# Will this change to a Trainium2 kernel pass its check?

The kernel runs 3 model parts in a row (whispd, granmoe, helium) on the 8 cores of one Trainium2 chip. It is written with Tile and Bass and kept as a source tree under src/, which a build step joins into one file. The check builds it, runs it in the instruction-level simulator with the race detector on, and compares the outputs with a reference. The source before the change passes.

## The change

~~~diff
--- a/src/common/stream.py
+++ b/src/common/stream.py
@@ -1,7 +1,7 @@
 RING = 8
 class Load:
-    def __init__(self, name, dst, src, after=(), ahead=RING):
-        self.name, self.dst, self.src, self.after, self.ahead = name, dst, src, after, ahead
+    def __init__(self, name, dst, src, after=()):
+        self.name, self.dst, self.src, self.after, self.ahead, self.gap = name, dst, src, after, RING, 0
 def slot(k, i):
     return k.sem(f"stream.{i % RING}")
 def complete(k, engine, i):
@@ -14,6 +14,8 @@
             if before >= 0:
                 complete(k, k.sp, before)
         k.sp.dma_start(out=load.dst, in_=load.src).then_inc(slot(k, i), 16)
+        for _ in range(load.gap):
+            k.sp.nop()
 def need(k, engine, index, name):
     complete(k, engine, index[name])
 
--- a/src/granmoe/experts.py
+++ b/src/granmoe/experts.py
@@ -55,11 +55,11 @@
     hidden(k, 0)
     for e in range(1, EXPERTS):
         products(k, e, ORDERS[e][:4], index)
-        if e < 3:
-            fold.matrix(k, e + 1, 0, index)
-        turned(k, e - 1)
-        if e < 3:
-            fold.matrix(k, e + 1, 1, index)
+        for m in (0, 1):
+            if m == 1:
+                turned(k, e - 1)
+            if e == 1:
+                fold.matrix(k, 3, m, index)
         products(k, e, ORDERS[e][4:], index)
         hidden(k, e)
         down(k, e - 1, index)
--- a/src/pace.py
+++ b/src/pace.py
@@ -1,17 +1,11 @@
 STEPS = (
-    ("wco.0", 5, ()),
-    ("wco.3", 3, ()),
-    ("wup.0", 8, (("kv.vals", 6),)),
-    ("wu0.4", 3, ()),
-    ("wd0.2", 8, (("cross.mix_t", 1),)),
-    ("wu1.4", 3, ()),
-    ("wd1.2", 8, (("mlp.part", 2),)),
-    ("wg2.0", 8, (("hand.act", 1), ("hand.dve", 1))),
+    ("wco.0", 5, 3),
+    ("wg0.0", 5, 8),
+    ("k_cache.0", 8, 0),
 )
 def set(loads):
-    steps, ahead = {name: (n, after) for name, n, after in STEPS}, loads[0].ahead
+    steps, (ahead, gap) = {name: (n, gap) for name, n, gap in STEPS}, (loads[0].ahead, 0)
     for load in loads:
-        ahead, after = steps.pop(load.name, (ahead, ()))
-        load.ahead, load.after = ahead, (*after, *load.after)
+        load.ahead, load.gap = ahead, gap = steps.pop(load.name, (ahead, gap))
     assert not steps, steps
 
--- a/src/schedule.py
+++ b/src/schedule.py
@@ -117,8 +117,9 @@
     tables.logs(k)
     mlp.down(k, index)
     handover.scatter(k)
+    fold.expert(k, 1, index)
     handover.emit(k)
-    fold.expert(k, 1, index)
+    fold.expert(k, 2, index)
 def granmoe(k, index):
     cache.zeros(k)
     exchange.blank_elsewhere(k, k.t.y0_rest, k.t.y1, k.t.y2)
~~~

## Review

The diff drops the after tuples in src/pace.py and adds nop gaps in src/common/stream.py. This look opens the issuing loop of stream.py to ask how ahead, after and the slot semaphores gate each load.

~~~text
$ cat -n src/common/stream.py | sed -n '1,40p'
1	RING = 8
2	class Load:
3	    def __init__(self, name, dst, src, after=(), ahead=RING):
4	        self.name, self.dst, self.src, self.after, self.ahead = name, dst, src, after, ahead
5	def slot(k, i):
6	    return k.sem(f"stream.{i % RING}")
7	def complete(k, engine, i):
8	    engine.wait_ge(slot(k, i), 16 * (i // RING + 1))
9	def issue(k, loads, first=0, end=None):
10	    for i, load in list(enumerate(loads))[first:end]:
11	        for name, count in load.after:
12	            k.sp.wait_ge(k.sem(name), count)
13	        for before in sorted({i - load.ahead, i - RING}):
14	            if before >= 0:
15	                complete(k, k.sp, before)
16	        k.sp.dma_start(out=load.dst, in_=load.src).then_inc(slot(k, i), 16)
17	def need(k, engine, index, name):
18	    complete(k, engine, index[name])
~~~

stream.py lines 9-16 gate each load on its after pairs and on loads i-ahead and i-8. The diff removes the ahead parameter of Load, so this look asks where Load is constructed, with which after or ahead, and where pace and issue are used.

~~~text
$ grep -rnE 'Load\(|ahead|pace|stream\.(issue|need)|\.after|after=|issue\(' src
src/pace.py:12:    steps, ahead = {name: (n, after) for name, n, after in STEPS}, loads[0].ahead
src/pace.py:14:        ahead, after = steps.pop(load.name, (ahead, ()))
src/pace.py:15:        load.ahead, load.after = ahead, (*after, *load.after)
src/schedule.py:1:from src import pace
src/schedule.py:15:    pace.set(every)
src/schedule.py:23:    stream.issue(k, every, 0, 1)
src/schedule.py:25:    stream.issue(k, every, 1)
src/common/arena.py:2:from types import SimpleNamespace
src/common/arena.py:21:    t = SimpleNamespace()
src/common/stream.py:3:    def __init__(self, name, dst, src, after=(), ahead=RING):
src/common/stream.py:4:        self.name, self.dst, self.src, self.after, self.ahead = name, dst, src, after, ahead
src/common/stream.py:9:def issue(k, loads, first=0, end=None):
src/common/stream.py:11:        for name, count in load.after:
src/common/stream.py:13:        for before in sorted({i - load.ahead, i - RING}):
src/common/context.py:1:from types import SimpleNamespace
src/common/context.py:17:        self.at = SimpleNamespace(
src/whispd/loads.py:24:    return [Load(f"{dst}.{i}", w[:, n * i : n * i + n, :], src[:, n * i : n * i + n, :]) for i in range(pieces)]
src/whispd/loads.py:27:    mem = [Load(f"mem.{a}", k.t.mem[:, a:b, :], mem[:, a:b, :]) for a, b in ((0, 1), (1, 3), (3, 6))]
src/whispd/loads.py:29:    down = [Load(f"wdown.{m}", k.t.wdown[:, m, :], down[:, m, :]) for m in range(6)]
src/whispd/loads.py:31:        Load("x", k.t.x[0:96], k.ins["whispd_x"].rearrange("(p r) d -> r p d", p=2)),
src/granmoe/loads.py:16:                out += [Load(f"{short}{e}.{s + c}", dst[:, s + c : s + c + 2, :], rows[:, c : c + 2, :]) for c in range(0, n, 2)]
src/granmoe/loads.py:18:        out += [Load(f"wd{e}.{c}", dst[:, c, :], rows[:, c, :]) for c in range(4)]
src/helium/loads.py:15:        out += [Load(f"{name}_cache.{n}", dst[:, 8 * n : 8 * n + 8, :], src[:, 8 * n : 8 * n + 8, :], READ_OUT) for n in range(3)]
src/helium/loads.py:25:            out.append(Load(f"w{name}_h.{i}", dst[:, h, c : c + n, :], src[:, h, c : c + n, :], READ_OUT))
src/helium/loads.py:27:    out += [Load(f"woh.{i}", t.woh[:, 4 * i : 4 * i + 4, :], src[:, 4 * i : 4 * i + 4, :], after) for i in range(4)]
~~~

The grep shows no Load call passing ahead; after is passed positionally in src/helium/loads.py lines 15, 25 and 27. Calls to pace.set and stream.issue are in src/schedule.py lines 15-25. What is the load order, and what is the full engine program order there?

~~~text
$ cat -n src/schedule.py | sed -n '1,80p'
1	from src import pace
2	from src.common import consts, exchange, stream, tables, vectors, warm
3	from src.common.order import wait
4	from src.granmoe import combine, experts, fold
5	from src.granmoe import loads as granmoe_loads
6	from src.granmoe import tokens as granmoe_tokens
7	from src.helium import attend, cache, output
8	from src.helium import loads as helium_loads
9	from src.helium import qkv as helium_qkv
10	from src.helium import tokens as helium_tokens
11	from src.whispd import biases, cross_attn, cross_kv, cross_q, handover, loads, mlp, norms, out_proj, qkv, self_attn
12	NORM = 28
13	def emit(k):
14	    every = loads.weights(k) + granmoe_loads.weights(k) + helium_loads.caches(k) + helium_loads.weights(k)
15	    pace.set(every)
16	    index = {load.name: i for i, load in enumerate(every)}
17	    enter(k, every)
18	    whispd(k, index)
19	    granmoe(k, index)
20	    helium(k, index)
21	    settle(k)
22	def enter(k, every):
23	    stream.issue(k, every, 0, 1)
24	    vectors.fetch(k, k.sp, "gain", loads.group(k, "gain"))
25	    stream.issue(k, every, 1)
26	    tables.logs(k)
27	    k.locate()
28	    vectors.fetch(k, k.pool, "keys", loads.group(k, "keys"))
29	    consts.emit(k)
30	    consts.below_keys(k, 0, 3)
31	    vectors.fetch(k, k.pool, "values", loads.group(k, "values"))
32	    vectors.fetch(k, k.pool, "out", loads.below_x(k))
33	    exchange.meet(k)
34	    for name in ("cross", "mlp"):
35	        vectors.fetch(k, k.pool, name, loads.group(k, name))
36	    vectors.fetch(k, k.pool, "granmoe", granmoe_loads.vectors(k))
37	    vectors.fetch(k, k.pool, "helium", helium_loads.vectors(k))
38	def whispd(k, index):
39	    self_attention(k, index)
40	    cross_attention(k, index)
41	    feed_forward(k, index)
42	def self_attention(k, index):
43	    t = k.t
44	    wait(k, k.pe, ("consts.pool", 1), ("consts.dve", 2))
45	    warm.spin(k, 30, bank=3)
46	    norms.statistics(k, index)
47	    norms.normalize(k)
48	    cross_kv.turned(k, 0, index)
49	    cross_kv.lifted(k, 0)
50	    norms.first_gains(k)
51	    qkv.seed(k)
52	    biases.keys(k)
53	    norms.turn_in(k)
54	    cross_kv.product_keys(k, 0, index)
55	    cross_kv.keys_copied(k, 0)
56	    consts.below_keys(k, 3, 8)
57	    cross_kv.product_values(k, 0, index)
58	    cross_kv.values_copied(k, 0)
59	    qkv.queries(k, index)
60	    qkv.keys(k, index)
61	    cross_kv.turned(k, 1, index)
62	    cross_kv.lifted(k, 1)
63	    self_attn.scores(k)
64	    self_attn.maxima(k)
65	    consts.below_keys(k, 8, 12)
66	    qkv.values(k, index)
67	    self_attn.rows(k)
68	    biases.values(k)
69	    self_attn.shift(k)
70	    self_attn.mix(k)
71	    cross_kv.product_keys(k, 1, index)
72	    self_attn.turned(k)
73	    cross_kv.keys_copied(k, 1)
74	    out_proj.gather(k, "heads", t.mix_t, t.mix_all, ("self.dve", 7))
75	    source_tiles(k, index)
76	    out_proj.project(k, "heads", index, "wo", t.mix_all)
77	def source_tiles(k, index):
78	    for i in range(1, 6):
79	        if i < 5:
80	            cross_kv.turned(k, i + 1, index)
~~~

The grep pointed to lines 15, 25 and 27 of src/helium/loads.py as the Load calls that pass an after pair. Which semaphores and counts does READ_OUT name, and which destinations do those loads fill?

~~~text
$ cat -n src/helium/loads.py | sed -n '1,30p'
1	from src.common.stream import Load
2	READ_OUT = (("kv.pv", 6),)
3	READ_OUT2 = (("cq.pe", 1), ("heads2.pe", 2))
4	def vectors(k):
5	    t = k.t
6	    rows = [(t.hel_gain_in[:].rearrange("p (h c) -> p h c", h=2), k.ins["helium_g_a"].rearrange("(h p c) -> p h c", h=2, c=8))]
7	    for out, name in ((t.cos_in, "cos"), (t.sin_in, "sin")):
8	        src = k.ins["helium_" + name].rearrange("o i -> i o")
9	        rows += [(out[odd:128:2, :], src) for odd in (0, 1)]
10	    return rows
11	def caches(k):
12	    out = []
13	    for name in ("k", "v"):
14	        src, dst = k.ins[f"helium_{name}_past"].rearrange("b o s e -> s (b o) e"), getattr(k.t, name + "_cache")
15	        out += [Load(f"{name}_cache.{n}", dst[:, 8 * n : 8 * n + 8, :], src[:, 8 * n : 8 * n + 8, :], READ_OUT) for n in range(3)]
16	    return out
17	def weights(k):
18	    t, out = k.t, []
19	    for name, pieces in (("q", 4), ("k", 2), ("v", 2)):
20	        src = k.ins["helium_w_" + name].rearrange("(h p c) n -> p h c n", h=2, c=8)
21	        dst = getattr(t, f"w{name}_h")[:].rearrange("p (h c) n -> p h c n", h=2)
22	        n = 16 // pieces
23	        for i in range(pieces):
24	            h, c = divmod(n * i, 8)
25	            out.append(Load(f"w{name}_h.{i}", dst[:, h, c : c + n, :], src[:, h, c : c + n, :], READ_OUT))
26	    after, src = (*READ_OUT2, ("x2", 16)), k.ins["helium_w_o"].rearrange("(j p) n -> p j n", p=128)
27	    out += [Load(f"woh.{i}", t.woh[:, 4 * i : 4 * i + 4, :], src[:, 4 * i : 4 * i + 4, :], after) for i in range(4)]
28	    return out
~~~

schedule.py line 14 puts loads in the order whispd, granmoe, helium; helium loads keep their own after (kv.pv 6, but for woh three other pairs instead). The granmoe loads carry no after of their own, as the grep on Load showed. Where does each weight tensor lie, and what shares its bytes?

~~~text
$ grep -rnE . src/granmoe/plan.py
1:from src.common.arena import lay
2:from src.common.kinds import BF16, F32
3:from src.whispd import plan as before
4:EXPERTS, _ = lay("experts", 0, [(f"{n}{e}", [128, 4, 1024] if n == "wd" else [128, 8, 512], BF16) for e in range(4) for n in ("wg", "wu", "wd")])
5:CONSTS, CONSTS_END = lay("consts", before.CONSTS_END, [
6:    ("moe_gain_in", [128, 8], BF16),
7:    ("moe_gain", [128, 8], F32),
8:    ("gates", [128, 4], BF16),
9:    ("gated", [128, 4], F32),
10:    ("moe_squares", [128, 2], F32),
11:    ("moe_sum", [128, 1], F32),
12:    ("moe_rstd", [128, 1], F32),
13:])
14:LOW, LOW_END = lay("state", 0, [
15:    ("h_m", [128, 6, 128], BF16),
16:    ("eighth", [128, 1024], BF16),
17:    ("silu", [128, 2, 512], F32),
18:    ("hidden", [128, 2, 512], BF16),
19:    ("scratch", [128, 768], BF16),
20:])
21:assert LOW_END <= before.AT["keys_c"]
22:HIGH, HIGH_END = lay("state", before.AT["keys_c"], [
23:    ("hidden_t", [128, 2, 4, 128], BF16),
24:    ("part_m", [128, 1024], BF16),
25:    ("y1_own", [16, 1024], BF16),
26:])
27:assert HIGH_END <= before.AT["keys_c"] + 7680
28:FAR, FAR_END = lay("state", before.AT["values_c"], [
29:    ("y1_in", [128, 1024], BF16),
30:    ("y1", [128, 1024], BF16),
31:    ("x2_own", [3, 1024], BF16),
32:])
33:assert FAR_END <= before.AT["mem_t"] + 1536
34:FOLD, _ = lay("state", before.STATE_END, [("repeat", [128, 2, 512], BF16)])
35:PLACES = EXPERTS + CONSTS + LOW + HIGH + FAR + FOLD
~~~

schedule.py line 11 imports biases, mlp and others from src/whispd, and the grep showed the whispd loads at src/whispd/loads.py lines 24-31. How many loads precede wco.0 and in which order, so that index numbers can be computed?

~~~text
$ cat -n src/whispd/loads.py | sed -n '1,50p'
1	from src.common.stream import Load
2	from src.common.vectors import as_row, by_partition
3	from src.whispd import config as c
4	GAINS = {"g_a": c.GAIN_A, "b_a": c.BIAS_A, "g_c": c.GAIN_C, "b_c": c.BIAS_C, "g_m": c.GAIN_M, "b_m": c.BIAS_M}
5	ROWS = {"b_q": c.B_Q, "b_k": c.B_K, "b_v": c.B_V, "b_ck": c.B_CK, "b_cv": c.B_CV, "b_cq": c.B_CQ, "b_co": c.B_CO, "b_up": c.B_UP, "b_down": c.B_DOWN}
6	def vector(k, name):
7	    src = k.ins["whispd_" + name]
8	    if name in GAINS:
9	        return k.t.gains_in[:, GAINS[name] : GAINS[name] + 6], by_partition(src[:], 6)
10	    return k.t.rows[0:1, ROWS[name] : ROWS[name] + src.shape[0]], as_row(src[:])
11	GROUPS = {
12	    "gain": ("g_a", "b_a"),
13	    "keys": ("b_q", "b_ck", "b_k"),
14	    "values": ("b_cv", "b_v"),
15	    "cross": ("g_c", "b_c", "b_cq"),
16	    "mlp": ("b_co", "g_m", "b_m", "b_up", "b_down"),
17	}
18	def group(k, name):
19	    return [vector(k, v) for v in GROUPS[name]]
20	def below_x(k):
21	    return [(k.t.x[96:97, i, :], as_row(k.ins["whispd_b_o"][:])) for i in range(2)]
22	def _rows(k, dst, name, pieces=1):
23	    w, src, n = getattr(k.t, dst), k.ins["whispd_" + name].rearrange("(p c) n -> p c n", c=6), 6 // pieces
24	    return [Load(f"{dst}.{i}", w[:, n * i : n * i + n, :], src[:, n * i : n * i + n, :]) for i in range(pieces)]
25	def weights(k):
26	    mem = k.ins["whispd_mem"].rearrange("(p i) d -> p i d", p=128)
27	    mem = [Load(f"mem.{a}", k.t.mem[:, a:b, :], mem[:, a:b, :]) for a, b in ((0, 1), (1, 3), (3, 6))]
28	    down = k.ins["whispd_w_down"].rearrange("(m p) n -> p m n", p=128)
29	    down = [Load(f"wdown.{m}", k.t.wdown[:, m, :], down[:, m, :]) for m in range(6)]
30	    return [
31	        Load("x", k.t.x[0:96], k.ins["whispd_x"].rearrange("(p r) d -> r p d", p=2)),
32	        mem[0],
33	        *_rows(k, "wck", "w_ck"),
34	        *_rows(k, "wcv", "w_cv"),
35	        *_rows(k, "wq", "w_q"),
36	        *_rows(k, "wk", "w_k"),
37	        mem[1],
38	        *_rows(k, "wv", "w_v"),
39	        mem[2],
40	        *_rows(k, "wo", "w_o", 6),
41	        *_rows(k, "wcq", "w_cq"),
42	        *_rows(k, "wco", "w_co", 6),
43	        *_rows(k, "wup", "w_up", 6),
44	        *down,
45	    ]
~~~

granmoe/plan.py line 4 puts all twelve expert weights in area experts from 0; FOLD places repeat at STATE_END of whispd. The load order gives 9 loads from x to mem.3, before wo.0 at 9, wcq.0 at 15, wco.0 at 16. What does the helium plan put beside them?

~~~text
$ grep -rnE . src/helium/plan.py
1:from src.common.arena import lay
2:from src.common.kinds import BF16, F32
3:from src.granmoe import plan as before
4:from src.whispd import plan as whispd
5:STREAM, _ = lay("stream", 0, [
6:    ("wq_h", [128, 16, 256], BF16),
7:    ("wk_h", [128, 16, 128], BF16),
8:    ("wv_h", [128, 16, 128], BF16),
9:    ("k_cache", [128, 24, 128], BF16),
10:    ("v_cache", [128, 24, 128], BF16),
11:    ("woh", [128, 16, 256], BF16),
12:    ("keys_t", [128, 24, 130], BF16),
13:    ("q_sparse", [128, 1560], BF16),
14:    ("x2_in", [24, 1024], BF16),
15:    ("x2", [24, 1024], BF16),
16:    ("mix_ht", [128, 2, 24], BF16),
17:    ("mix_hall", [128, 16, 24], BF16),
18:    ("y_t", [128, 2, 24], BF16),
19:    ("y_own", [24, 256], BF16),
20:    ("y2", [24, 8, 256], BF16),
21:])
22:CONSTS, _ = lay("consts", before.CONSTS_END, [
23:    ("hel_gain_in", [128, 16], BF16),
24:    ("hel_gain", [128, 16], F32),
25:    ("cos_in", [128, 1], BF16),
26:    ("sin_in", [128, 1], BF16),
27:    ("turn_by", [128, 4], F32),
28:    ("turned_cos", [128, 128], BF16),
29:    ("turn_all", [128, 128], BF16),
30:])
31:LOW, LOW_END = lay("state", before.LOW_END, [
32:    ("h_h", [128, 16, 24], BF16),
33:    ("squares", [128, 192], BF16),
34:    ("hel_rstd", [128, 24], F32),
35:    ("qk_t", [128, 72], BF16),
36:    ("v_t", [128, 24], BF16),
37:    ("v_new", [24, 128], BF16),
38:    ("hel_max", [64, 1], F32),
39:    ("hel_sum", [64, 1], F32),
40:    ("weights", [64, 129], F32),
(48 lines in all)
~~~

granmoe/plan.py builds on CONSTS_END (line 5), AT (lines 21, 22, 27, 28 and 33) and STATE_END (line 34) of src/whispd/plan.py. The diff drops the waits before wup.0 on kv.vals and others: which whispd tiles share bytes with the expert weights, wup, wco or wdown?

~~~text
$ cat -n src/whispd/plan.py | sed -n '1,80p'
1	from src.common import plan as shared
2	from src.common.arena import lay
3	from src.common.kinds import BF16, F32
4	STREAM, _ = lay("stream", 0, [
5	    ("wq", [128, 6, 192], BF16),
6	    ("wk", [128, 6, 192], BF16),
7	    ("wv", [128, 6, 192], BF16),
8	    ("mem", [128, 6, 768], BF16),
9	    ("wck", [128, 6, 192], BF16),
10	    ("wcv", [128, 6, 192], BF16),
11	    ("wo", [128, 6, 768], BF16),
12	    ("wcq", [128, 6, 192], BF16),
13	    ("wco", [128, 6, 768], BF16),
14	    ("wup", [128, 6, 768], BF16),
15	    ("wdown", [128, 6, 768], BF16),
16	])
17	CONSTS, CONSTS_END = lay("consts", shared.END, [
18	    ("rows", [1, 3456], BF16),
19	    ("gains_in", [128, 36], BF16),
20	    ("gains", [128, 36], F32),
21	    ("k_bias", [128, 2, 3], F32),
22	    ("v_bias", [128, 2, 192], BF16),
23	])
24	STATE, STATE_END = lay("state", 0, [
25	    ("x", [97, 2, 768], BF16),
26	    ("xn", [96, 2, 768], BF16),
27	    ("h_t", [128, 6, 192], BF16),
28	    ("ln_stats", [96, 2, 2, 6], F32),
29	    ("ln_mean", [96, 2, 2], F32),
30	    ("ln_rstd", [96, 2], F32),
31	    ("ln_shift", [96, 1], F32),
32	    ("neg", [96, 3], BF16),
33	    ("neg9", [96, 9], F32),
34	    ("inverse", [96, 3], F32),
35	    ("queries", [128, 3, 96], BF16),
36	    ("keys", [128, 3, 192], BF16),
37	    ("values", [96, 2, 3, 65], BF16),
38	    ("probs", [96, 2, 288], BF16),
39	    ("mixed", [96, 192], BF16),
40	    ("mix_t", [32, 576], BF16),
41	    ("mix_all", [128, 6, 96], BF16),
42	    ("queries_c", [128, 3, 96], BF16),
43	    ("keys_c", [128, 12, 3, 128], BF16),
44	    ("values_c", [128, 12, 208], BF16),
45	    ("mem_t", [128, 2, 6, 128], BF16),
46	    ("mix_t2", [32, 576], BF16),
47	    ("mix_all2", [128, 6, 96], BF16),
48	    ("slices", [96, 768], BF16),
49	    ("y0", [128, 768], BF16),
50	])
51	AT = {name: at for name, _, _, _, at in STATE}
52	OVER_X, _ = lay("state", AT["x"], [("probs_c", [128, 3, 12, 96], BF16)])
53	OVER_PROBS, _ = lay("state", AT["x"], [("quarter_x", [96, 768], F32)])
54	OVER_KEYS, _ = lay("state", AT["keys_c"], [
55	    ("hid_t", [128, 6, 96], BF16),
56	    ("part", [96, 768], BF16),
57	])
58	OWN, OVER_END = lay("state", AT["keys_c"] + 7680, [("own", [24, 768], BF16)])
59	AT |= {name: at for name, _, _, _, at in OVER_KEYS}
60	assert OVER_END <= AT["values_c"]
61	OVER_MEM, _ = lay("state", AT["mem_t"] + 1536, [("y0_rest", [64, 768], BF16)])
62	PLACES = STREAM + CONSTS + STATE + OWN + OVER_MEM + OVER_X + OVER_PROBS + OVER_KEYS
~~~

schedule.py line 4 imports experts and fold from src/granmoe, and the diff moves fold.expert 2 before the experts and fold.matrix 3 into the pass e equal to 1. Which semaphores, counts and slots does fold use, and do they depend on the expert number?

~~~text
$ cat -n src/granmoe/fold.py | sed -n '1,60p'
1	from src.common.kinds import ADD, FN, MUL
2	from src.common.order import wait
3	from src.common.stream import need
4	from src.granmoe.loads import block
5	REPEAT = 6
6	def matrix(k, e, m, index):
7	    t, w = k.t, ("wg", "wu")[m]
8	    rows = getattr(t, f"{w}{e}")
9	    need(k, k.act, index, f"{w}{e}.{block(REPEAT)}")
10	    need(k, k.dve, index, f"{w}{e}.{block(0)}")
11	    for c in (0, 1):
12	        n = 4 * e + 2 * m + c
13	        gain = lambda slot: t.moe_gain[:, slot : slot + 1]
14	        wait(k, k.act, ("moe.fd", max(n - 1, 0)), ("moe.gain", 1))
15	        k.act.activation(out=t.repeat[:, n % 2, :], in_=rows[:, REPEAT + c, :], func=FN.Copy, scale=gain(REPEAT + c)).then_inc(k.sem("moe.fa"), 1)
16	        wait(k, k.dve, ("moe.fa", n + 1), ("moe.gain", 1))
17	        k.dve.scalar_tensor_tensor(out=rows[:, c, :], in0=rows[:, c, :], scalar=gain(c), in1=t.repeat[:, n % 2, :], op0=MUL, op1=ADD).then_inc(k.sem("moe.fd"), 1)
18	def expert(k, e, index):
19	    for m in (0, 1):
20	        matrix(k, e, m, index)
~~~

The experts hunk changes the order of fold.matrix and turned in src/granmoe/experts.py. How do products, turned, hidden and down wait on fold and on each other, and with which counts?

~~~text
$ cat -n src/granmoe/experts.py | sed -n '1,75p'
1	from src.common import exchange
2	from src.common.kinds import FN, MUL
3	from src.common.matmul import chain
4	from src.common.order import wait
5	from src.common.stream import need
6	from src.common.transpose import turn
7	from src.granmoe import fold, tokens
8	from src.granmoe.config import EXPERTS
9	from src.granmoe.loads import block
10	ORDERS = (tokens.ORDER, *((2, 3, 4, 5, 0, 1),) * (EXPERTS - 1))
11	def products(k, e, slots, index):
12	    t, ring, order = k.t, e % 2, ORDERS[e]
13	    seen = {(w, block(slot)) for w in ("wg", "wu") for slot in order[: order.index(slots[0])]}
14	    for slot in slots:
15	        if e == 0:
16	            wait(k, k.pe, ("mlp.act", 2), ("mlp.part", 2))
17	            tokens.ready(k, k.pe, slot)
18	        if slot == 0:
19	            wait(k, k.pe, ("moe.fd", 4 * e + 4))
20	        for w, bank, done, used in (("wg", 4, "moe.g", "moe.silu"), ("wu", 6, "moe.u", "moe.hid")):
21	            if slot == order[0] and e >= 2:
22	                wait(k, k.pe, (used, e - 1))
23	            if (w, block(slot)) not in seen:
24	                need(k, k.pe, index, f"{w}{e}.{block(slot)}")
25	                seen.add((w, block(slot)))
26	            last = k.pe.matmul(k.ps[bank + ring][:, :], lhsT=t.h_m[:, slot, :], rhs=getattr(t, f"{w}{e}")[:, slot, :], start=slot == order[0], stop=slot == order[-1], skip_group_check=True)
27	            if slot == order[-1]:
28	                last.then_inc(k.sem(done), 1)
29	def hidden(k, e):
30	    t, ring = k.t, e % 2
31	    wait(k, k.act, ("moe.g", e + 1), ("moe.hid", max(e - 1, 0)), ("moe.rs", 2))
32	    k.act.activation(out=t.silu[:, ring, :], in_=k.ps[4 + ring][:, :], func=FN.Silu, scale=t.moe_rstd[:, 0:1]).then_inc(k.sem("moe.silu"), 1)
33	    wait(k, k.dve, ("moe.u", e + 1), ("moe.silu", e + 1), ("moe.t", max(e - 1, 0)), ("moe.gated", 1))
34	    k.dve.scalar_tensor_tensor(out=t.hidden[:, ring, :], in0=k.ps[6 + ring][:, :], scalar=t.gated[:, e : e + 1], in1=t.silu[:, ring, :], op0=MUL, op1=MUL).then_inc(k.sem("moe.hid"), 1)
35	def turned(k, e):
36	    t, ring = k.t, e % 2
37	    wait(k, k.pe, ("moe.hid", e + 1), ("moe.hid_t", max(e - 1, 0)))
38	    turn(k.pe, [(k.pb[2 + ring][:, 128 * c : 128 * c + 128], t.hidden[:, ring, c:512:4]) for c in range(4)], t.ident).then_inc(k.sem("moe.t"), 1)
39	    wait(k, k.dve, ("moe.t", e + 1))
40	    if e == 0:
41	        exchange.left(k, k.dve, *((name, exchange.WITHIN) for name in ("slices", "heads", "heads2")))
42	    k.dve.tensor_copy(out=t.hidden_t[:, ring], in_=k.pb[2 + ring][:, 0:512].rearrange("f (c t) -> f c t", c=4)).then_inc(k.sem("moe.hid_t"), 1)
43	def down(k, e, index):
44	    t = k.t
45	    wait(k, k.pe, ("moe.hid_t", e + 1))
46	    for n in (0, 1):
47	        for c in range(4):
48	            if n == 0:
49	                need(k, k.pe, index, f"wd{e}.{c}")
50	            last = chain(k.pe, k.ps[n][:, :], [(t.hidden_t[:, e % 2, c, :], getattr(t, f"wd{e}")[:, c, 512 * n : 512 * n + 512])], opens=e == 0 and c == 0)
51	        if e == EXPERTS - 1:
52	            last.then_inc(k.sem("moe.y"), 1)
53	def emit(k, index):
54	    products(k, 0, ORDERS[0], index)
55	    hidden(k, 0)
56	    for e in range(1, EXPERTS):
57	        products(k, e, ORDERS[e][:4], index)
58	        if e < 3:
59	            fold.matrix(k, e + 1, 0, index)
60	        turned(k, e - 1)
61	        if e < 3:
62	            fold.matrix(k, e + 1, 1, index)
63	        products(k, e, ORDERS[e][4:], index)
64	        hidden(k, e)
65	        down(k, e - 1, index)
66	    turned(k, EXPERTS - 1)
67	    down(k, EXPERTS - 1, index)
~~~

Fold counts n = 4e+2m+c still rise in order, if expert 0 precedes. Layout sums: wo lies at stream 20736-29952, v_cache at 22528-28672, k_cache at 16384-22528. The caches keep the wait on kv.pv 6. Does out_proj.project of wo (line 76) come before or after the sixth kv.pv in source_tiles?

~~~text
$ cat -n src/schedule.py | sed -n '74,133p'
74	    out_proj.gather(k, "heads", t.mix_t, t.mix_all, ("self.dve", 7))
75	    source_tiles(k, index)
76	    out_proj.project(k, "heads", index, "wo", t.mix_all)
77	def source_tiles(k, index):
78	    for i in range(1, 6):
79	        if i < 5:
80	            cross_kv.turned(k, i + 1, index)
81	            cross_kv.lifted(k, i + 1)
82	        if i > 1:
83	            cross_kv.product_keys(k, i, index)
84	            cross_kv.keys_copied(k, i)
85	        cross_kv.product_values(k, i, index)
86	        cross_kv.values_copied(k, i)
87	        if i == 2:
88	            out_proj.seed_x(k, index)
89	        if i == 3:
90	            cross_kv.piece(k, 0)
91	            cross_q.seed(k)
92	            norms.other_gains(k)
93	    cross_kv.piece(k, 1)
94	def cross_attention(k, index):
95	    t = k.t
96	    wait(k, k.pe, ("kv.keys", 12))
97	    warm.spin(k, 24, bank=6)
98	    norms.before_cross(k)
99	    cross_q.emit(k, index)
100	    warm.spin(k, 8, bank=6)
101	    cross_attn.emit(k, lambda: out_proj.seed_bias(k))
102	    cross_attn.finish(k)
103	    out_proj.gather(k, "heads2", t.mix_t2, t.mix_all2, ("cross.mix_t", 1))
104	    mlp.seed(k)
105	    warm.spin(k, 36, bank=3)
106	    granmoe_tokens.gain(k)
107	    fold.expert(k, 0, index)
108	    consts.emit_folds(k)
109	    cache.rotation(k)
110	    out_proj.project(k, "heads2", index, "wco", t.mix_all2)
111	def feed_forward(k, index):
112	    warm.spin(k, NORM, bank=3)
113	    norms.before_mlp(k)
114	    tables.gelu(k)
115	    mlp.up(k, index)
116	    mlp.quarter(k)
117	    tables.logs(k)
118	    mlp.down(k, index)
119	    handover.scatter(k)
120	    handover.emit(k)
121	    fold.expert(k, 1, index)
122	def granmoe(k, index):
123	    cache.zeros(k)
124	    exchange.blank_elsewhere(k, k.t.y0_rest, k.t.y1, k.t.y2)
125	    granmoe_tokens.turned(k)
126	    granmoe_tokens.factor(k)
127	    tables.silu(k)
128	    granmoe_tokens.eighth(k)
129	    experts.emit(k, index)
130	    combine.part(k)
131	def helium(k, index):
132	    tables.logs(k)
133	    combine.scatter_helium(k)
~~~

Line 76 stands after source_tiles, whose last product_values and piece(k, 1) precede it, so wo may still be read past kv.pv 6. Who increments kv.pv, on which engine, what reads wo in project, and whether both lay calls for stream share one base?

~~~text
$ grep -rnE 'kv\.pv|"stream"|def (project|lay|product_values|piece|gather)|heads2?\.pe|\{name\}\.pe|getattr\((k\.)?t, (f"\{?w|w|name)|READ_OUT' src
src/common/arena.py:8:for _name, _size in (("stream", 59904), ("experts", 98304), ("consts", 12800), ("state", 41824)):
src/common/arena.py:12:def lay(region, start, rows):
src/common/exchange.py:8:def gather(k, name, out, src, pattern, **sizes):
src/whispd/cross_kv.py:22:    wait(k, k.act, ("kv.turned", i + 1), ("kv.pv", max(i - 1, 0)))
src/whispd/cross_kv.py:33:def product_values(k, i, index):
src/whispd/cross_kv.py:38:    chain(k.pe, k.ps[VALUES[i]][:, 0:192], [(mem_t[:, c, :], t.wcv[:, c, :]) for c in range(6)], opens=True).then_inc(k.sem("kv.pv"), 1)
src/whispd/cross_kv.py:43:    wait(k, k.act, ("kv.pv", i + 1))
src/whispd/cross_kv.py:46:def piece(k, n):
src/whispd/plan.py:4:STREAM, _ = lay("stream", 0, [
src/whispd/out_proj.py:18:def gather(k, name, src, out, after):
src/whispd/out_proj.py:21:def project(k, name, index, weights, mixed):
src/whispd/out_proj.py:22:    w = getattr(k.t, weights)
src/granmoe/experts.py:26:            last = k.pe.matmul(k.ps[bank + ring][:, :], lhsT=t.h_m[:, slot, :], rhs=getattr(t, f"{w}{e}")[:, slot, :], start=slot == order[0], stop=slot == order[-1], skip_group_check=True)
src/granmoe/experts.py:50:            last = chain(k.pe, k.ps[n][:, :], [(t.hidden_t[:, e % 2, c, :], getattr(t, f"wd{e}")[:, c, 512 * n : 512 * n + 512])], opens=e == 0 and c == 0)
src/granmoe/fold.py:8:    rows = getattr(t, f"{w}{e}")
src/granmoe/loads.py:17:        rows, dst = k.ins["granmoe_w_down"][e].rearrange("(p c) n -> p c n", c=4), getattr(k.t, f"wd{e}")
src/granmoe/combine.py:15:def gather_helium(k):
src/helium/plan.py:5:STREAM, _ = lay("stream", 0, [
src/helium/loads.py:2:READ_OUT = (("kv.pv", 6),)
src/helium/loads.py:3:READ_OUT2 = (("cq.pe", 1), ("heads2.pe", 2))
src/helium/loads.py:14:        src, dst = k.ins[f"helium_{name}_past"].rearrange("b o s e -> s (b o) e"), getattr(k.t, name + "_cache")
src/helium/loads.py:15:        out += [Load(f"{name}_cache.{n}", dst[:, 8 * n : 8 * n + 8, :], src[:, 8 * n : 8 * n + 8, :], READ_OUT) for n in range(3)]
src/helium/loads.py:21:        dst = getattr(t, f"w{name}_h")[:].rearrange("p (h c) n -> p h c n", h=2)
src/helium/loads.py:25:            out.append(Load(f"w{name}_h.{i}", dst[:, h, c : c + n, :], src[:, h, c : c + n, :], READ_OUT))
src/helium/loads.py:26:    after, src = (*READ_OUT2, ("x2", 16)), k.ins["helium_w_o"].rearrange("(j p) n -> p j n", p=128)
src/helium/qkv.py:13:def project(k, index):
~~~

The grep answered: src/whispd/cross_kv.py line 38 increments kv.pv on the PE queue at each product_values, arena.py line 8 lists one stream region, and project fetches its weight tile at out_proj.py line 22; its matmul lines were not shown. What does the check report for cache loads over wo?

## Verdict

1. The change drops the semaphore waits of src/pace.py (among them cross.mix_t 1, mlp.part 2, hand.act 1) and puts nops after loads; it also moves the folds of experts 2 and 3.
2. Folds: fold.py lines 12-17 count n = 4e+2m+c. The order 0, 1, 2, 3 remains, so the counts hold. The expert loads have no after pair and stand before the helium loads (schedule.py line 14), so a deadlock there is unlikely.
3. Expert weights lie in their own region (arena.py line 8, granmoe/plan.py line 4), so their early loading overwrites no whispd weight.
4. Stream region: by whispd/plan.py lines 5-11, wo takes bytes 20736-29952. By helium/plan.py lines 6-10, k_cache takes 16384-22528 and v_cache 22528-28672. k_cache.2 starts at 16384+4096 = 20480, so it and v_cache cover part of wo.
5. Before, the issuing queue waited for cross.mix_t 1 and mlp.part 2 ahead of the caches; both likely follow the product with wo.
6. Now the caches wait for kv.pv 6 and earlier loads. The sixth kv.pv comes from product_values at i = 5 (schedule.py line 85, cross_kv.py line 38), while out_proj.project with wo is emitted later, at line 76. Nops and load completions order no cache write after a read of wo.
7. woh reaches 36864, over wo, wcq and wco, but waits for cq.pe and heads2.pe (helium/loads.py line 3). The lines incrementing these were not read; this stays open and weighs less.
8. The risk that weighs most: the write of k_cache.2 and v_cache is unordered with the reads of wo, a data race.

Forecast: data race.

## The check

~~~text
tile_stack_whispd_granmoe_helium.py: 47 modules, 1657 lines
E   concourse.bass_interp.WorkerRaceCondition: Worker process crashed during simulation: 1 (exit code 1), 2 (exit code 1), 6 (exit code 1), 7 (exit code 1), 8 (exit code 1)
E   Worker 1 raised bass_rust.RaceCondition: Single-core race (core 0)
E   READ(timed_kernel/wo_111) without proper synchronization with prior op WRITE(timed_kernel/k_cache_186) that updates stream.4 to 176, but this READ only waited on stream.4 >= 32. The prior op is SDMA packets on HWDGE queue of SP (qSPDynamicHW) engines 0,1,2,3,4,5,6,7,8,9,10,11,12,13,14,15 (#86 on engine 0).
E   Prior Instruction I-891 :  SP DMACopy wait:S[stream.4]>=160 out=[dt.bfloat16@timed_kernel/k_cache_186_set+2048:[[3072, 128], [128, 8], [1, 128]]] in=[dt.bfloat16@helium_k_past_set+262144:[[128, 128], [16384, 8], [1, 128]]] queue=qSPDynamicHW mode=Copy oob_is_err=True cce_op=AluOpType.bypass single_packet=False ant_dge_precooked=True  update:S[stream.4]+=16 layer=timed_kernel
E   Current Instruction I-7122 :  PE Matmult wait:S[heads]>=32 out=[dt.float32@banks_set:[[4096, 96], [1, 512]]] in=[dt.bfloat16@timed_kernel/wo_111_set:[[4608, 128], [1, 512]], dt.bfloat16@timed_kernel/mix_all_137_set:[[576, 128], [1, 96]]] start_tensor_calc=False stop_tensor_calc=False tile_size=(128, 128) tile_position=(0, 0)  layer=timed_kernel
E   Prior WRITE AP: PhysicalAccessPattern(ap=[[3072, 128], [128, 8], [1, 128]], offset=2048, dtype=dt.bfloat16, dynamic_ap_info=None, memref='timed_kernel/k_cache_186', memsetref='timed_kernel/k_cache_186_set', shape_register=None, bass_ap=None)
E   Current READ AP: PhysicalAccessPattern(ap=[[4608, 128], [1, 512]], offset=0, dtype=dt.bfloat16, dynamic_ap_info=None, memref='timed_kernel/wo_111', memsetref='timed_kernel/wo_111_set', shape_register=None, bass_ap=None)
E   Shadow view of prior WRITE:504
E   Shadow view of current READ:523
E   Prior Instruction Traceback:
E     File "test_sim_stack_whispd_granmoe_helium.py", line 1161, in test_tile_stack_whispd_granmoe_helium
E       _rtest()
E     File "test_sim_stack_whispd_granmoe_helium.py", line 867, in test_tile_stack_whispd_granmoe_helium
E       _ret = tile_stack_whispd_granmoe_helium_kernel(tc, ins, outs)
E     File "src/main.py:19, in tile_stack_whispd_granmoe_helium_kernel
E       schedule__emit(k)
E     File "src/schedule.py:17, in schedule__emit
E       schedule__enter(k, every)
E     File "src/schedule.py:25, in schedule__enter
E       common_stream__issue(k, every, 1)
E     File "src/common/stream.py:16, in common_stream__issue
E       k.sp.dma_start(out=load.dst, in_=load.src).then_inc(common_stream__slot(k, i), 16)
E   Current Instruction Traceback:
E     File "test_sim_stack_whispd_granmoe_helium.py", line 1161, in test_tile_stack_whispd_granmoe_helium
E       _rtest()
E     File "test_sim_stack_whispd_granmoe_helium.py", line 867, in test_tile_stack_whispd_granmoe_helium
E       _ret = tile_stack_whispd_granmoe_helium_kernel(tc, ins, outs)
E     File "src/main.py:19, in tile_stack_whispd_granmoe_helium_kernel
E       schedule__emit(k)
E     File "src/schedule.py:18, in schedule__emit
E       schedule__whispd(k, index)
E     File "src/schedule.py:39, in schedule__whispd
E       schedule__self_attention(k, index)
E     File "src/schedule.py:76, in schedule__self_attention
E       whispd_out_proj__project(k, "heads", index, "wo", t.mix_all)
E     File "src/whispd/out_proj.py:27, in whispd_out_proj__project
E       common_matmul__chain(k.pe, k.ps[bank][0:whispd_config__ROWS, 0 : hi - lo], [(mixed[:, j, :], w[:, j, lo:hi]) for j in range(6)]).then_inc(k.sem(name + ".pe"), 1)
E     File "src/common/matmul.py:4, in common_matmul__chain
E       last = pe.matmul(out, lhsT=lhs_t, rhs=rhs, start=opens and i == 0, stop=i == len(pairs) - 1, skip_group_check=True)
E   caused by RuntimeError: in instruction I-7122: OpDebugInfo(OpDebugInfoData { op_name: None, tensorizer_id: None, filename: Some("tile_stack_whispd_granmoe_helium.py"), lineno: Some(245), bass_funcname: Some("common_matmul__chain"), kernel_name: Some("test_tile_stack_whispd_granmoe_helium:timed_kernel"), 
E   (The other workers' errors are in this exception's `raised`, and on stderr.)
1 failed
~~~

## Finding the cause

The check names a WRITE of k_cache unordered with the READ of wo by the matmul at src/whispd/out_proj.py line 27, as traced. That chain increments heads.pe. This look asks how many heads.pe increments project makes, and where cq.pe stands relative to them.

~~~text
$ cat -n src/whispd/out_proj.py | sed -n '1,50p'
1	from src.common import exchange
2	from src.common.kinds import ds
3	from src.common.matmul import chain, row
4	from src.common.order import wait
5	from src.common.stream import need
6	from src.whispd.config import B_CO, ROWS
7	HALVES = ((0, 0, 512), (1, 512, 768))
8	def seed_x(k, index):
9	    need(k, k.pe, index, "x")
10	    wait(k, k.pe, ("vec.out", 32), ("consts.pool", 4), ("bias.dve", 3), ("kv.keys", 4))
11	    x = k.t.x[:].rearrange("q p d -> q (p d)")
12	    for bank, lo, hi in HALVES:
13	        chain(k.pe, k.ps[bank][0:ROWS, 0 : hi - lo], [(k.t.seat[:], x[:, ds(k.at.pe_half + lo, hi - lo)])], opens=True)
14	def seed_bias(k):
15	    wait(k, k.pe, ("vec.mlp", 80), ("ln_c.dve", 5), ("ln_c.act", 3))
16	    for bank, lo, hi in HALVES:
17	        row(k.pe, k.ps[bank][0:ROWS, 0 : hi - lo], k.t.ones[0:1, 0:96], k.t.rows[0:1, B_CO + lo : B_CO + hi])
18	def gather(k, name, src, out, after):
19	    wait(k, k.pool, after)
20	    exchange.within_half(k, name, lambda g, member: (out[32 * g : 32 * g + 32].rearrange("p j q -> p (j q)"), src[:]))
21	def project(k, name, index, weights, mixed):
22	    w = getattr(k.t, weights)
23	    for i in range(6):
24	        need(k, k.pe, index, f"{weights}.{i}")
25	    exchange.landed(k, k.pe, name, exchange.WITHIN)
26	    for bank, lo, hi in HALVES:
27	        chain(k.pe, k.ps[bank][0:ROWS, 0 : hi - lo], [(mixed[:, j, :], w[:, j, lo:hi]) for j in range(6)]).then_inc(k.sem(name + ".pe"), 1)
28	def residual(k, name):
29	    return [(k.ps[bank][0:ROWS, 0 : hi - lo], lo, [(name + ".pe", bank + 1)]) for bank, lo, hi in HALVES]
~~~

The caches now may land early, so compute that follows them can also move. schedule.py line 7 imports cache from src/helium. What does cache write into the stream region after the caches arrive, and on which waits?

~~~text
$ cat -n src/helium/cache.py | sed -n '1,70p'
1	from src.common.kinds import ADD, FREE, MUL
2	from src.common.order import wait
3	from src.common.stream import need
4	from src.common.transpose import turn
5	from src.helium.config import E
6	GROUP = 8
7	def zeros(k):
8	    wait(k, k.pool, ("mlp.down", 2))
9	    for i, (tensor, value) in enumerate(((k.t.q_sparse, 0.0), (k.t.ones_all, 1.0))):
10	        wait(k, k.pool, ("cache.zero", i))
11	        k.pool.memset(tensor[:], value).then_inc(k.sem("cache.zero"), 1)
12	def rotation(k):
13	    t, dve, d = k.t, k.dve, k.sem("rot.dve")
14	    even, odd = slice(0, 127, 2), slice(1, 128, 2)
15	    wait(k, dve, ("vec.helium", 80))
16	    dve.tensor_copy(out=t.hel_gain[:], in_=t.hel_gain_in[:]).then_inc(d, 1)
17	    dve.tensor_reduce(out=t.turn_by[:, 0:1], in_=t.ident[:, even], axis=FREE, op=ADD).then_inc(d, 1)
18	    dve.tensor_copy(out=t.turn_by[:, 3:4], in_=t.cos_in[:]).then_inc(d, 1)
19	    dve.wait_ge(d, 3)
20	    dve.tensor_scalar(out=t.turn_by[:, 1:2], in0=t.turn_by[:, 0:1], scalar1=2.0, scalar2=-1.0, op0=MUL, op1=ADD).then_inc(d, 1)
21	    dve.wait_ge(d, 4)
22	    dve.tensor_tensor(out=t.turn_by[:, 2:3], in0=t.turn_by[:, 1:2], in1=t.sin_in[:], op=MUL).then_inc(d, 1)
23	    dve.tensor_scalar(out=t.turned_cos[:], in0=t.ident[:], scalar1=t.turn_by[:, 3:4], scalar2=None, op0=MUL).then_inc(d, 1)
24	    dve.wait_ge(d, 6)
25	    for out, src in ((even, odd), (odd, even)):
26	        dve.scalar_tensor_tensor(out=t.turn_all[:, out], in0=t.ident[:, src], scalar=t.turn_by[:, 2:3], in1=t.turned_cos[:, out], op0=MUL, op1=ADD).then_inc(d, 1)
27	def keys(k, n, index):
28	    t, bank = k.t, k.pb[5 + n]
29	    need(k, k.pe, index, f"k_cache.{n}")
30	    turn(k.pe, [(bank[:, E * i : E * i + E], t.k_cache[:, GROUP * n + i, :]) for i in range(GROUP)], t.ident).then_inc(k.sem("cache.turned"), 1)
31	    engine = k.act if n == 1 else k.dve
32	    wait(k, engine, ("cache.turned", n + 1), ("mlp.down", 2))
33	    copy = engine.copy if n == 1 else engine.tensor_copy
34	    copy(out=t.keys_t[:, GROUP * n : GROUP * n + GROUP, 0:E], in_=bank[:, :].rearrange("e (b s) -> e b s", b=GROUP)).then_inc(k.sem("cache.copied" if n == 1 else "cache.copied_dve"), 1)
~~~

helium/plan.py puts keys_t at 36864-43104, q_sparse at 43104-46224 and woh at 28672-36864 of stream, over wo, wcq and wco and part of wup. Who writes these tiles, and where are hand.act, hand.dve, mlp.part, cross.mix_t and cq.pe set or waited for?

~~~text
$ grep -rnE 'keys_t\b|q_sparse|x2_in|mix_ht|hand\.(act|dve)|mlp\.part|mlp\.act|cross\.mix_t|cq\.pe|heads2?\.pe|kv\.vals|cache\.[a-z]+\(|helium_qkv' src
src/schedule.py:9:from src.helium import qkv as helium_qkv
src/schedule.py:103:    out_proj.gather(k, "heads2", t.mix_t2, t.mix_all2, ("cross.mix_t", 1))
src/schedule.py:109:    cache.rotation(k)
src/schedule.py:124:    cache.zeros(k)
src/schedule.py:135:    cache.keys(k, 0, index)
src/schedule.py:136:    cache.keys(k, 1, index)
src/schedule.py:138:    cache.keys(k, 2, index)
src/schedule.py:142:    helium_qkv.project(k, index)
src/schedule.py:143:    helium_qkv.rotate(k)
src/schedule.py:155:    sent = {"meet": 16, "heads": within, "kv.in0": 16, "kv.in1": 16, "heads2": within, "slices": within, "x2_in": 16, "x2": 16, "y1_in": 16, "mix_h": 16, "y1": 8}
src/whispd/cross_attn.py:40:    wait(k, k.pe, ("cross.exp", u - 1) if u >= 2 else ("kv.vals", 6))
src/whispd/cross_attn.py:100:    k.dve.tensor_copy(out=t.mix_t2[:], in_=k.pb[2][0:32, 0:576]).then_inc(k.sem("cross.mix_t"), 1)
src/whispd/cross_q.py:21:    last.then_inc(k.sem("cq.pe"), 1)
src/whispd/cross_q.py:22:    k.act.wait_ge(k.sem("cq.pe"), 1)
src/whispd/cross_kv.py:37:    wait(k, k.pe, ("kv.vals", max(i - 1, 0)), ("kv.mem_t", i + 1))
src/whispd/cross_kv.py:45:    k.act.copy(out=values(k.t, i)[:, :, 0:E], in_=by_head).then_inc(k.sem("kv.vals"), 1)
src/whispd/cross_kv.py:48:    wait(k, k.pool, ("kv.keys", 2 * hi), ("kv.vals", hi))
src/whispd/handover.py:19:    wait(k, k.pool, ("mlp.part", 2))
src/whispd/handover.py:30:    k.act.copy(out=t.own[:, 0:512], in_=k.ps[2][0:OWN, :]).then_inc(k.sem("hand.act"), 1)
src/whispd/handover.py:32:    k.dve.tensor_copy(out=t.own[:, 512:768], in_=k.ps[3][0:OWN, 0:256]).then_inc(k.sem("hand.dve"), 1)
src/whispd/handover.py:33:    wait(k, k.pool, ("hand.act", 1), ("hand.dve", 1))
src/whispd/mlp.py:31:        k.act.activation(out=t.hid_t[:, 3 * i : 3 * i + 3, :], in_=k.ps[4 + i][:, 0:288].rearrange("f (m q) -> f m q", m=3), func=FN.Gelu_apprx_tanh).then_inc(k.sem("mlp.act"), 1)
src/whispd/mlp.py:42:            wait(k, k.pe, ("mlp.act", m // 3 + 1))
src/whispd/mlp.py:47:        k.dve.tensor_tensor(out=t.part[:, lo:hi], in0=k.ps[6 + bank][0:ROWS, 0 : hi - lo], in1=t.quarter_x[:, lo:hi], op=ADD).then_inc(k.sem("mlp.part"), 1)
src/whispd/norms.py:31:    wait(k, k.pe, ("kv.vals", 6))
src/granmoe/tokens.py:16:    wait(k, k.pe, ("hand.act", 1), ("hand.dve", 1))
src/granmoe/experts.py:16:            wait(k, k.pe, ("mlp.act", 2), ("mlp.part", 2))
src/granmoe/combine.py:14:    exchange.scatter(k, "x2_in", k.t.x2_in[:], k.t.part_m[1:49:2, :], "R (S i) c -> S (R i) c")
src/granmoe/combine.py:17:    exchange.landed(k, k.pe, "x2_in")
src/granmoe/combine.py:20:        chain(k.pe, k.ps[n][0:3, :], [(t.fold3[:], t.x2_in[:, 512 * n : 512 * n + 512])], opens=True).then_inc(k.sem("x2.pe"), 1)
src/helium/plan.py:12:    ("keys_t", [128, 24, 130], BF16),
src/helium/plan.py:13:    ("q_sparse", [128, 1560], BF16),
src/helium/plan.py:14:    ("x2_in", [24, 1024], BF16),
src/helium/plan.py:16:    ("mix_ht", [128, 2, 24], BF16),
src/helium/cache.py:9:    for i, (tensor, value) in enumerate(((k.t.q_sparse, 0.0), (k.t.ones_all, 1.0))):
src/helium/cache.py:34:    copy(out=t.keys_t[:, GROUP * n : GROUP * n + GROUP, 0:E], in_=bank[:, :].rearrange("e (b s) -> e b s", b=GROUP)).then_inc(k.sem("cache.copied" if n == 1 else "cache.copied_dve"), 1)
src/helium/loads.py:3:READ_OUT2 = (("cq.pe", 1), ("heads2.pe", 2))
src/helium/attend.py:12:    chain(k.pe, out, [(t.q_sparse[:, PAIRS * b : PAIRS * b + PAIRS], t.keys_t[:, b, 0:KEYS]) for b in range(B)], opens=True).then_inc(k.sem("hel.pe"), 1)
src/helium/attend.py:51:    k.dve.tensor_copy(out=t.mix_ht[:], in_=k.ps[4][:, 0 : G * B].rearrange("e (b g) -> e g b", g=G)).then_inc(k.sem("hel.dve"), 1)
src/helium/attend.py:53:    exchange.gather(k, "mix_h", t.mix_hall[:].rearrange("p (r g) b -> p r (g b)", g=G), t.mix_ht[:].rearrange("p g b -> p (g b)"), "R p c -> S p R c")
(42 lines in all)
~~~

project emits two chains, so heads.pe reaches 2 after the last wo read (out_proj.py lines 26-27). cache.py lines 8 and 32 wait for mlp.down 2 before writing q_sparse and keys_t. The cache loads wait for kv.pv 6, but for no semaphore that follows the reads of wo. Does the kernel pass once they wait for heads.pe 2?

The race detector names the load of k_cache.1 or a later piece, issued at src/common/stream.py line 16, against the wo matmul of src/whispd/out_proj.py line 27. The reported write has offset 2048 in elements, so it is k_cache.2: 16 slots of 128. It spans stream bytes 20480-22528, and wo begins at 20736. READ_OUT in src/helium/loads.py line 2 waits for kv.pv 6, which cross_kv.product_values raises inside source_tiles (schedule.py lines 75 and 85), before project reads wo at line 76. The removed rows of src/pace.py made the queue wait for cross.mix_t 1, mlp.part 2, hand.act 1 and hand.dve 1 before the caches. The replacement STEPS hold load counts and nops, so nothing orders these writes after the wo reads.

~~~diff
--- a/src/helium/loads.py
+++ b/src/helium/loads.py
@@ -1,5 +1,5 @@
 from src.common.stream import Load
-READ_OUT = (("kv.pv", 6),)
+READ_OUT = (("kv.pv", 6), ("heads.pe", 2))
 READ_OUT2 = (("cq.pe", 1), ("heads2.pe", 2))
 def vectors(k):
     t = k.t
~~~

The check likely passes. The cache loads follow both wo chains through heads.pe 2, woh already waits for cq.pe and heads2.pe, and no load needed before the wo product stands behind the caches on the SP queue.

~~~text
tile_stack_whispd_granmoe_helium.py: 47 modules, 1657 lines
Relative error of output 0 in the simulator: 4.685e-03
Relative error of output 1 in the simulator: 5.063e-03
Relative error of output 2 in the simulator: 6.052e-03
1 passed
~~~

## Why

The change removed from `src/pace.py` the waits on cross.mix_t, mlp.part, hand.act and hand.dve that stood ahead of the cache loads on the SP queue. The loads' own kv.pv 6 is reached in `source_tiles`, before `out_proj.project` reads wo. k_cache.2 fills stream bytes 20480 to 22528 and wo begins at 20736; the check reported RaceCondition on this write and the wo matmul. With heads.pe 2 added to `READ_OUT` in `src/helium/loads.py`, the single edit, the check passed. v_cache also overlaps wo, but the runs do not isolate it.

In these runs, a cache load over wo raced when kv.pv 6 and waits on earlier loads were all that held it back, and held when a wait on a semaphore raised after the wo product, on the load itself or earlier in its queue, preceded it.

Read before the verdict: src/common/stream.py:1-40, src/schedule.py:1-80, src/helium/loads.py:1-30, src/whispd/loads.py:1-50, src/whispd/plan.py:1-80, src/granmoe/fold.py:1-60, src/granmoe/experts.py:1-75, src/schedule.py:74-133.
